# Will this change to a Trainium2 kernel pass its check?

The kernel runs 3 model parts in a row (electra, cnx2, lstm) on the 8 cores of one Trainium2 chip. It is written with Tile and Bass and kept as a source tree under src/, which a build step joins into one file. The check builds it, runs it in the instruction-level simulator with the race detector on, and compares the outputs with a reference. The source before the change passes.

## The change

~~~diff
--- a/src/cnx2/layer.py
+++ b/src/cnx2/layer.py
@@ -1,5 +1,5 @@
 from src.cnx2 import conv, ffn, finish, prepare, response
-from src.common.exchange import Mail
+from src.common.exchange import Mail, probe
 from src.common.pe import spin
 from src.electra import leave
 def run(env, s, loads):
@@ -11,6 +11,7 @@
     for b in range(2):
         conv.norm(env, s, conv.conv(env, s, b, lambda k: k % 4 if b == 0 else k))
         conv.share(env, s, h_mail)
+        probe(env, s, f"c{b}h1", (h_mail[1].arrived, h_mail[1].arrived.n))
         if b == 0:
             finish.enter(env, s)
         finish.residual(env, s, b)
@@ -23,9 +24,12 @@
             s.need(env.nc.gpsimd, "c_hall1")
             leave.share(env, s)
         ffn.up(env, s, b)
+        probe(env, s, f"c{b}up", (s.pe, s.pe.n))
         response.share(env, s, b, z_mail)
         ffn.down(env, s, b, 0, a_mail, {1: lambda: response.weigh(env, s)})
         ffn.down(env, s, b, 1, y_mail, {})
+        if b:
+            probe(env, s, f"c{b}z", (z_mail.arrived, z_mail.arrived.n))
         finish.add(env, s)
         response.factor(env, s)
         if b == 0:
--- a/src/common/constants.py
+++ b/src/common/constants.py
@@ -2,7 +2,7 @@
 from src.common.arena import BF16, F32
 PLAN = [
     ("ident", (128, 128), BF16), ("ones", (128, 128), BF16), ("mean32", (128, 128), F32), ("part", (128, 32), BF16), ("zeros", (128, 512), BF16),
-    ("half", (128, 4), F32), ("eps5", (128, 1), F32), ("eps6", (128, 1), F32), ("tiny", (128, 1), F32), ("edge", (128, 2), F32), ("edges", (128, 9), F32), ("warm", (1, 32), F32), ("hello", (1, 8), F32),
+    ("half", (128, 4), F32), ("eps5", (128, 1), F32), ("eps6", (128, 1), F32), ("tiny", (128, 1), F32), ("edge", (128, 2), F32), ("edges", (128, 9), F32), ("warm", (1, 32), F32), ("hello", (1, 8), F32), ("probe", (16, 8), F32),
 ]
 def identity(env):
     masks.make_identity(env.nc, env.arena["ident"][:])
--- a/src/common/env.py
+++ b/src/common/env.py
@@ -10,6 +10,7 @@
         self.transfers = []
         self.stream = Stream(self)
         self.warmed = 0
+        self.probes = 0
         self.pid = {}
     def read_core_index(self, queue):
         self.pid[queue] = {"sp": self.nc.sync, "act": self.nc.scalar, "pool": self.nc.gpsimd}[queue].partition_id()
--- a/src/common/exchange.py
+++ b/src/common/exchange.py
@@ -26,4 +26,13 @@
     s.need(env.nc.gpsimd, "half")
     mail.send(env, a["hello"][:].rearrange("p (r f) -> p r f", f=1), a["half"][0:1, 0:1], "repeat", "R p f -> S p R f")
     mail.close(s, ["hello"], ["half"])
+def probe(env, s, name, *marks):
+    nc, a = env.nc, env.arena
+    mail = Mail(env, f"pr_{name}")
+    i = env.probes
+    env.probes += 1
+    for line, m in marks:
+        line.hold(nc.gpsimd, m)
+    mail.send(env, a["probe"][i:i + 1, :].rearrange("p (r f) -> p r f", f=1), a["half"][i:i + 1, 0:1], "repeat", "R p f -> S p R f")
+    mail.close(s, ["probe"], ["half"])
 
--- a/src/electra/layer.py
+++ b/src/electra/layer.py
@@ -1,4 +1,5 @@
 from src.cnx2 import prepare as cnx2
+from src.common.exchange import probe
 from src.common.pe import spin
 from src.electra import attend, ffn, leave, loads, qkv, rows
 from src.lstm import prepare as lstm
@@ -13,8 +14,11 @@
     groups(s, env.nc.gpsimd, *by_pool(0))
     spin(env, s, (2, 0), 8)
     marks = rows.mix_out(env, s)
+    probe(env, s, "e0mix", *s.board["e_mixR"])
+    probe(env, s, "e1ln1", (s.dve, marks[-1]))
     spin(env, s, (2, 0), 6)
     hid = ffn.up(env, s, marks, lambda: cnx2.diagonals(env, s, 0, 3, 7))
+    probe(env, s, "e2up", (s.pe, s.pe.n))
     cnx2.cols(env, s, 1, (2, 0))
     lstm.initial(env, s, (2, 1))
     groups(s, env.nc.gpsimd, *by_pool(1))
~~~

## Review

The change adds probe calls, each one a Mail sent from the Pool engine's queue with its own name. The question here is how src/common/exchange.py defines Mail, its semaphores, its send and its close.

~~~text
$ cat -n src/common/exchange.py | sed -n '1,40p'
1	from src.common.lines import Line
2	ARRIVED = 16
3	class Mail:
4	    def __init__(self, env, name, renew=False):
5	        self.name, self.renew, self.outs = name, renew, []
6	        self.arrived = Line(env.tc, f"{name}_in", ARRIVED, fresh=True)
7	        env.transfers.append(self.arrived)
8	        self.own(env)
9	    def own(self, env):
10	        self.sent = Line(env.tc, f"{self.name}_out{len(self.outs) or ''}", env.nc.gpsimd.remote_dma_broadcast_local_sem_inc)
11	        self.outs.append(self.sent)
12	        env.transfers.append(self.sent)
13	    def send(self, env, dst, src, kind, pattern, **sizes):
14	        if self.renew and self.sent.n:
15	            self.own(env)
16	        env.nc.gpsimd.remote_dma_broadcast_einops(dst, src, self.arrived.sem, self.sent.sem, sizes=sizes or None, **{kind: pattern})
17	        self.arrived.n += ARRIVED
18	        self.sent.n += self.sent.step
19	        return self.arrived.n
20	    def close(self, s, dst, src):
21	        s.done(self.arrived, self.arrived.n, *dst)
22	        for sent in self.outs:
23	            s.done(sent, sent.n, *src)
24	def hello(env, s):
25	    a, mail = env.arena, Mail(env, "hello")
26	    s.need(env.nc.gpsimd, "half")
27	    mail.send(env, a["hello"][:].rearrange("p (r f) -> p r f", f=1), a["half"][0:1, 0:1], "repeat", "R p f -> S p R f")
28	    mail.close(s, ["hello"], ["half"])
~~~

Each Mail makes a Line named with _in and one with _out, and close records marks through s.done on the destination and source. The question here is how src/common/lines.py allocates the semaphore of a Line, and what hold does.

~~~text
$ cat -n src/common/lines.py | sed -n '1,80p'
1	from contextlib import contextmanager
2	class Line:
3	    def __init__(self, tc, name, step=1, fresh=False):
4	        self.sem, self.step, self.n, self.name = tc.alloc_semaphore(name, fresh=fresh), step, 0, name
5	    def __call__(self, inst):
6	        inst.then_inc(self.sem, self.step)
7	        self.n += self.step
8	        return self.n
9	    def hold(self, engine, mark):
10	        engine.wait_ge(self.sem, mark)
11	class Section:
12	    def __init__(self, env, done):
13	        self.env, self.done_at, self.board, self.credit = env, done, {}, {}
14	        self.pe, self.act, self.dve, self.pool = env.lines
15	    def done(self, line, mark, *names):
16	        whole = [self.env.arena[n][:] if isinstance(n, str) else self.env.arena.pair_of(n) for n in names]
17	        self.done_at.setdefault((line.sem, mark), []).extend(whole)
18	    def close_lines(self):
19	        for line in (*self.env.lines, *self.env.transfers):
20	            if line.n:
21	                self.done_at.setdefault((line.sem, line.n), [])
22	    def note(self, name, *marks):
23	        self.board[name] = marks
24	    def need(self, engine, *names):
25	        for name in names:
26	            for line, mark in self.board[name]:
27	                line.hold(engine, mark)
28	    def meet(self, *engines):
29	        for engine in engines:
30	            for line in self.env.lines:
31	                line.hold(engine, line.n)
32	    def give(self, bank, line, mark):
33	        self.credit[bank] = (line, mark)
34	    def take(self, bank):
35	        if bank in self.credit:
36	            line, mark = self.credit.pop(bank)
37	            line.hold(self.env.nc.tensor, mark)
38	        return self.env.arena.banks[bank[0]][:, bank[1], :]
39	@contextmanager
40	def section(env, name):
41	    done = {}
42	    with env.tc.tile_critical(name=name, done=done):
43	        sec = Section(env, done)
44	        yield sec
45	        sec.close_lines()
~~~

The change adds a tile named probe to the PLAN in src/common/constants.py. The question here is where PLAN and the arena are turned into memory in src/.

~~~text
$ grep -rnE 'PLAN|Arena|arena import|"half"' src
src/electra/plan.py:1:from src.common.arena import BF16, F32
src/electra/attend.py:4:from src.common.arena import BF16
src/cnx2/plan.py:2:from src.common.arena import BF16, F32
src/common/norm.py:20:    s.need(nc.gpsimd, "half")
src/common/norm.py:21:    return s.pool(nc.gpsimd.tensor_tensor(out=mv[:, 2:3], in0=mv[:, 1:2], in1=env.arena["half"][0:mv.shape[0], 0:1], op=Op.pow))
src/common/arena.py:10:class Arena:
src/common/tables.py:4:    s.need(env.nc.scalar, "half")
src/common/tables.py:5:    m = s.act(env.nc.scalar.activation(a["warm"][0:1, i:i + 1], a["half"][0:1, 2:3], func))
src/common/tables.py:6:    s.done(s.act, m, "warm", "half")
src/common/constants.py:2:from src.common.arena import BF16, F32
src/common/constants.py:3:PLAN = [
src/common/constants.py:5:    ("half", (128, 4), F32), ("eps5", (128, 1), F32), ("eps6", (128, 1), F32), ("tiny", (128, 1), F32), ("edge", (128, 2), F32), ("edges", (128, 9), F32), ("warm", (1, 32), F32), ("hello", (1, 8), F32),
src/common/constants.py:14:    s.dve(nc.vector.memset(a["half"][:, 0:2], -0.5))
src/common/constants.py:15:    s.note("half", (s.dve, s.dve(nc.vector.memset(a["half"][:, 2:4], 0.5))))
src/common/constants.py:16:    s.done(s.dve, s.dve.n, "half", "ones", "zeros", "part", "mean32", "eps5", "eps6", "tiny")
src/common/columns.py:1:from src.common.arena import BF16
src/common/env.py:1:from src.common.arena import Arena
src/common/env.py:8:        self.arena = Arena(tc.nc)
src/common/exchange.py:26:    s.need(env.nc.gpsimd, "half")
src/common/exchange.py:27:    mail.send(env, a["hello"][:].rearrange("p (r f) -> p r f", f=1), a["half"][0:1, 0:1], "repeat", "R p f -> S p R f")
src/common/exchange.py:28:    mail.close(s, ["hello"], ["half"])
src/common/map.py:3:from src.common.arena import TOTAL
src/common/map.py:7:    small = a.stack(0, constants.PLAN + cnx2.CONSTS + cnx2.SHARED + lstm.CONSTS)
src/lstm/recur.py:3:from src.common.arena import BF16
src/lstm/layer.py:10:PLAN = {
src/lstm/layer.py:43:    nc, names = env.nc, PLAN.get(i, [])
src/lstm/plan.py:1:from src.common.arena import BF16, F32
src/lstm/prepare.py:2:from src.common.arena import BF16
src/lstm/post.py:76:        s.done(s.pool, s.pool.n, "l_mv", "half")
src/build.py:3:The modules import each other as usual, by full path: "from src.common.arena import place", "from src.common import arena".
~~~

The grep showed that src/common/map.py stacks constants.PLAN first at offset 0, followed by the other small lists. The question here is what the growth of that stack by the probe tile does to the rest of the map.

~~~text
$ cat -n src/common/map.py | sed -n '1,60p'
1	from src.cnx2 import plan as cnx2
2	from src.common import constants
3	from src.common.arena import TOTAL
4	from src.electra import plan as electra
5	from src.lstm import plan as lstm
6	def place(a):
7	    small = a.stack(0, constants.PLAN + cnx2.CONSTS + cnx2.SHARED + lstm.CONSTS)
8	    weights = a.stack(small, electra.WEIGHTS)
9	    assert a.stack(small, lstm.MLP + lstm.POST_ROWS) <= weights
10	    kept = a.stack(weights, electra.KEPT + cnx2.MAIL + cnx2.KEPT)
11	    state = a.stack(kept, lstm.STATE)
12	    bridge = a.stack(state, electra.CONSTS + electra.BRIDGE)
13	    work = max(a.stack(bridge, electra.FRONT), a.stack(bridge, electra.BACK), a.stack(state, cnx2.WORK))
14	    cweights = a.stack(work, cnx2.WEIGHTS)
15	    assert a.stack(work, lstm.POST) <= cweights
16	    end = a.stack(cweights, lstm.RECUR + lstm.STORED)
17	    assert end <= TOTAL
~~~

The map calls a stack function of the arena and imports TOTAL. The question here is how src/common/arena.py sizes and limits the places.

~~~text
$ cat -n src/common/arena.py | sed -n '1,80p'
1	from concourse import mybir
2	BF16, F32 = mybir.dt.bfloat16, mybir.dt.float32
3	SIZE = {BF16: 2, F32: 4}
4	TOTAL = 212736
5	def nbytes(shape, dtype):
6	    n = SIZE[dtype]
7	    for s in shape[1:]:
8	        n *= s
9	    return -(-n // 32) * 32
10	class Arena:
11	    def __init__(self, nc):
12	        self.nc = nc
13	        self.base = -(-nc.sbuf_base // 64) * 64
14	        nc.alloc_sbuf_tensor("arena", [128, TOTAL], mybir.dt.uint8)
15	        self.at = {}
16	        self.banks = [nc.alloc_psum_tensor(f"pair{i}", [128, 2, 512], F32) for i in range(4)]
17	    def stack(self, start, plan):
18	        for name, shape, dtype in plan:
19	            t = self.nc.alloc_sbuf_tensor_at(name, list(shape), dtype, offset=self.base + start)
20	            self.at[name] = t
21	            start += nbytes(shape, dtype)
22	        assert start <= TOTAL, (plan[-1][0], start)
23	        return start
24	    def __getitem__(self, name):
25	        return self.at[name]
26	    def pair_of(self, ap):
27	        return next(b for b in self.banks if b.name == ap.tensor.name)[:]
~~~

In src/cnx2/layer.py the probe of c{b}h1 follows conv.share. The question here is how conv.share orders its sends on Pool and which engine waits precede them.

~~~text
$ cat -n src/cnx2/conv.py | sed -n '1,72p'
1	from concourse import mybir
2	from concourse.alu_op_type import AluOpType as Op
3	from src.cnx2.config import CH, HK, KT, OWN, PAD, TAPS
4	from src.common import tables
5	from src.common.pe import spin
6	from src.common.views import repeat
7	Act = mybir.ActivationFunctionType
8	HALF = HK * OWN
9	def conv(env, s, b, source):
10	    nc, a, out = env.nc, env.arena, []
11	    s.need(nc.tensor, "c_xb", f"c_diag{b}")
12	    for h in range(2):
13	        ps = s.take((0, h))[:, PAD:PAD + HALF]
14	        for i in range(HK):
15	            for j in range(TAPS):
16	                mm = nc.tensor.matmul(ps[:, OWN * i:OWN * i + OWN], lhsT=a[f"c_diag{b}"][:, KT * j + HK * h + i, :],
17	                                      rhs=a["c_xb"][:, source(HK * h + i), j:j + OWN], start=j == 0, stop=j == TAPS - 1)
18	        out.append(s.pe(mm))
19	    s.done(s.pe, s.pe.n, f"c_diag{b}", "c_xb")
20	    return out
21	def norm(env, s, conved):
22	    nc, a, pe, act, dve = env.nc, env.arena, s.pe, s.act, s.dve
23	    mean, std, rstd = a["c_mean"], a["c_std"], a["c_rstd"]
24	    us = [a.banks[0][:, h, PAD:PAD + HALF].rearrange("p (k t) -> p k t", k=HK) for h in range(2)]
25	    half = lambda name, h: a[name][:, HK * h:HK * h + HK, :]
26	    pe.hold(nc.scalar, conved[0])
27	    copied = [(act, act(nc.scalar.activation(half("c_u", 0), us[0], Act.Copy)))]
28	    pe.hold(nc.vector, conved[1])
29	    copied.append((dve, dve(nc.vector.tensor_copy(out=half("c_u", 1), in_=us[1]))))
30	    total = s.take((2, 1))[:, PAD:PAD + OWN]
31	    for h in range(2):
32	        copied[h][0].hold(nc.tensor, copied[h][1])
33	        for k in range(HK * h, HK * h + HK):
34	            mm = nc.tensor.matmul(total, lhsT=a["ones"][:], rhs=a["c_u"][:, k, :], start=k == 0, stop=k == KT - 1)
35	    m = pe(mm)
36	    spin(env, s, (1, 0), 2)
37	    pe.hold(nc.vector, m)
38	    m = dve(nc.vector.tensor_scalar(out=mean[:], in0=total, scalar1=1.0 / CH, scalar2=None, op0=Op.mult))
39	    s.give((2, 1), dve, m)
40	    dve.hold(nc.vector, m)
41	    squares = s.take((2, 0))[:, PAD:PAD + OWN]
42	    act.hold(nc.vector, copied[0][1])
43	    for h in range(2):
44	        m = dve(nc.vector.tensor_tensor(out=half("c_c", h), in0=us[h], in1=repeat(mean[:], HK), op=Op.subtract))
45	        s.give((0, h), dve, m)
46	        dve.hold(nc.scalar, m)
47	        m = act(nc.scalar.activation(half("c_sq", h), half("c_c", h), Act.Square))
48	        act.hold(nc.tensor, m)
49	        for k in range(HK * h, HK * h + HK):
50	            mm = nc.tensor.matmul(squares, lhsT=a["ones"][:], rhs=a["c_sq"][:, k, :], start=k == 0, stop=k == KT - 1)
51	    m = pe(mm)
52	    pe.hold(nc.scalar, m)
53	    m = act(nc.scalar.activation(std[:], squares, Act.Sqrt, scale=1.0 / CH, bias=a["eps6"][:]))
54	    s.give((2, 0), act, m)
55	    act.hold(nc.vector, m)
56	    m = dve(nc.vector.reciprocal(rstd[:], std[:]))
57	    dve.hold(nc.vector, m)
58	    for h in range(2):
59	        out = a[f"c_h{h}"][:].rearrange("p (k t) -> p k t", k=HK)
60	        s.note(f"c_h{h}", (dve, dve(nc.vector.tensor_tensor(out=out, in0=half("c_c", h), in1=repeat(rstd[:], HK), op=Op.mult))))
61	    tables.warm(env, s, Act.Gelu_apprx_tanh)
62	    s.done(pe, pe.n, "c_u", "c_sq")
63	    s.done(act, act.n, "c_u", "c_sq", "c_c", "c_std")
64	    s.done(dve, dve.n, "c_u", "c_mean", "c_c", "c_std", "c_rstd", "c_h0", "c_h1")
65	def share(env, s, mails):
66	    for h in range(2):
67	        s.need(env.nc.gpsimd, f"c_h{h}")
68	        m = mails[h].send(env, env.arena[f"c_hall{h}"][:], env.arena[f"c_h{h}"][:], "repeat", "R p f -> S p R f")
69	        s.note(f"c_hall{h}", (mails[h].arrived, m))
~~~

conv.share waits for c_h0 and c_h1 from the vector engine. The question here is whether PE in ffn.up of src/cnx2/ffn.py waits for Pool work that would stand behind the probe.

~~~text
$ cat -n src/cnx2/ffn.py | sed -n '1,80p'
1	from concourse import mybir
2	from concourse.alu_op_type import AluOpType as Op
3	from src.cnx2.config import COL, HK, KT, MT, OWN, PAD, POS, WIN
4	from src.common.pe import zero
5	from src.common.views import windows
6	Act = mybir.ActivationFunctionType
7	UP = ((3, 0), (3, 1), (2, 1))
8	DOWN = (((0, 0), (0, 1), (1, 0), (1, 1), (2, 0), (2, 1)), ((3, 0), (3, 1), (0, 0), (0, 1), (1, 0), (1, 1)))
9	def up(env, s, b):
10	    nc, a, pe, act, dve = env.nc, env.arena, s.pe, s.act, s.dve
11	    s.need(nc.tensor, f"c_wup{b}", "ones", "zeros")
12	    for k in range(KT if b == 0 else 0):
13	        zero(env, s.take((k // 2, k % 2)))
14	    ps = [s.take(bank)[:, PAD:PAD + POS] for bank in UP]
15	    hall = [a[f"c_hall{h}"][:].rearrange("p r (k t) -> p r k t", k=HK) for h in range(2)]
16	    def part(m, h):
17	        for i in range(HK):
18	            k = HK * h + i
19	            mm = nc.tensor.matmul(ps[m].rearrange("p (r t) -> p r t", t=OWN), lhsT=a[f"c_wup{b}"][:, k, 128 * m:128 * m + 128],
20	                                  rhs=hall[h][:, :, i, :], start=k == 0, stop=k == KT - 1)
21	        return mm
22	    s.need(nc.tensor, "c_hall0")
23	    part(0, 0)
24	    part(1, 0)
25	    s.need(nc.tensor, "c_hall1")
26	    marks = [pe(part(0, 1)), pe(part(1, 1))]
27	    part(2, 0)
28	    marks.append(pe(part(2, 1)))
29	    for m in range(MT):
30	        pe.hold(nc.scalar, marks[m])
31	        g = act(nc.scalar.activation(a["c_hid"][:, m, :], ps[m], Act.Gelu_apprx_tanh, bias=a[f"c_bup{b}"][:, m:m + 1]))
32	        s.give(UP[m], act, g)
33	        s.note(f"c_hid{m}", (act, g))
34	        act.hold(nc.vector, g)
35	        q = dve(nc.vector.scalar_tensor_tensor(out=a["c_junk"][:, m, :], in0=a["c_hid"][:, m, :], scalar=1.0, in1=a["c_hid"][:, m, :], op0=Op.mult, op1=Op.mult, accum_out=a["c_ssq"][:, m:m + 1]))
36	    s.note("c_ssq", (dve, q))
37	    s.done(pe, pe.n, "c_hall0", "c_hall1", f"c_wup{b}")
38	    s.done(act, g, f"c_bup{b}")
39	    s.done(dve, dve.n, "c_junk", "c_ssq")
40	def down(env, s, b, part, mails, hooks):
41	    nc, a, pe, act, dve = env.nc, env.arena, s.pe, s.act, s.dve
42	    w, hid, ls = a[f"c_wdown{b}"], a[("c_hid", "c_hidg")[part]], a[f"c_col{b}"][:, COL["ls"]:COL["ls"] + KT]
43	    banks, ps, evac = DOWN[part], {}, []
44	    def product(k, ms):
45	        if k not in ps:
46	            ps[k] = s.take(banks[k])
47	            if banks[k][0] == 3:
48	                for edge in (slice(0, PAD), slice(PAD + POS, 2 * PAD + POS)):
49	                    nc.tensor.matmul(ps[k][:, edge], lhsT=a["ones"][:], rhs=a["zeros"][:, 0:PAD], start=True, stop=True)
50	        for m in ms:
51	            mm = nc.tensor.matmul(ps[k][:, PAD:PAD + POS], lhsT=w[:, m, 128 * k:128 * k + 128], rhs=hid[:, m, :], start=m == 0, stop=m == MT - 1)
52	        return mm
53	    if part == 0:
54	        env.stream.hold(nc.tensor, f"c_wdown{b}")
55	        for m in (0, 1):
56	            s.need(nc.tensor, f"c_hid{m}")
57	            for k in range(KT - 1):
58	                product(k, [m])
59	        s.need(nc.tensor, "c_hid2")
60	    else:
61	        s.need(nc.tensor, f"c_hidg{MT - 1}")
62	    for e in (nc.scalar, nc.vector):
63	        for mail in mails:
64	            mail.sent.hold(e, mail.sent.n)
65	    for k in range(KT):
66	        mark = pe(product(k, range(MT) if part or k == KT - 1 else [MT - 1]))
67	        src = windows(ps[k], 0, OWN, 8, WIN)
68	        dst = a["c_send"][:, 2 * part + k // HK, :, :].rearrange("p s (k t) -> p s k t", k=HK)[:, :, k % HK, :]
69	        if k % 2 == 0:
70	            pe.hold(nc.scalar, mark)
71	            evac.append((act, act(nc.scalar.activation(dst, src, Act.Copy, scale=ls[:, k:k + 1]))))
72	        else:
73	            pe.hold(nc.vector, mark)
74	            evac.append((dve, dve(nc.vector.tensor_scalar_mul(dst, src, ls[:, k:k + 1]))))
75	        s.give(banks[k], *evac[k])
76	        if k in hooks:
77	            hooks[k]()
78	        if k % HK == HK - 1:
79	            h = k // HK
80	            for line, m in evac[-2:]:
~~~

The stack rounds to 32 bytes and asserts TOTAL of 212736. The map stacks several lists and adds 32 bytes for probe at the end of constants.PLAN. The question here is what bytes src/cnx2/plan.py adds to the stack.

~~~text
$ cat -n src/cnx2/plan.py | sed -n '1,45p'
1	from src.cnx2.config import CH, COLS, HK, KT, MT, OWN, POS, TAPS, WIN
2	from src.common.arena import BF16, F32
3	WEIGHTS = [(f"c_{n}{b}", s, BF16) for b in range(2) for n, s in (
4	    ("wup", (128, KT, 384)), ("wdown", (128, MT, CH)), ("diag", (128, TAPS * KT, 128)))]
5	CONSTS = [(f"c_{n}{b}", s, d) for b in range(2) for n, s, d in (
6	    ("stage", (COLS, 128), BF16), ("col", (128, COLS), F32), ("colb", (128, COLS), BF16), ("bup", (128, MT), F32), ("lsb", (128, KT), F32))]
7	SHARED = [("c_xb", (128, KT, WIN), BF16)]
8	WORK = [
9	    ("c_x", (128, KT, WIN), F32), ("c_u", (128, KT, OWN), BF16), ("c_sq", (128, KT, OWN), BF16), ("c_c", (128, KT, OWN), F32),
10	    ("c_mean", (128, OWN), F32), ("c_std", (128, OWN), F32), ("c_rstd", (128, OWN), F32),
11	    ("c_h0", (128, HK * OWN), BF16), ("c_h1", (128, HK * OWN), BF16), ("c_hid", (128, MT, POS), BF16), ("c_junk", (128, MT, POS), BF16),
12	    ("c_ssq", (128, 4), F32), ("c_size", (128, 3), F32), ("c_sizes", (128, 8, 3), F32), ("c_gs", (128, 4), F32), ("c_den", (128, 4), F32),
13	    ("c_junk2", (128, 24), F32),
14	    ("c_send", (128, 4, 8, HK * WIN), BF16), ("c_recv", (128, 4, 8, HK * WIN), BF16), ("c_hidg", (128, MT, POS), BF16),
15	]
16	MAIL = [("c_hall0", (128, 8, HK * OWN), BF16), ("c_hall1", (128, 8, HK * OWN), BF16)]
17	KEPT = [("c_y1", (128, 2, HK * OWN), BF16), ("y1all", (128, 2, 8, HK * OWN), BF16), ("y1t", (128, KT, POS), BF16)]
~~~

The map ends with lstm.RECUR and lstm.STORED on top of cnx2.WEIGHTS. The question here is what bytes src/lstm/plan.py adds to the stack.

~~~text
$ cat -n src/lstm/plan.py | sed -n '1,50p'
1	from src.common.arena import BF16, F32
2	from src.lstm.config import BATCH, H, MID, ROWS, SLOTS, STEPS, UNITS, V
3	RECUR = [("l_win", (128, SLOTS, 4, UNITS), BF16), ("l_wback", (128, SLOTS, 4, UNITS), BF16)]
4	MLP = [("l_wmup", (128, SLOTS, MID), BF16), ("l_wmdown", (128, 3, H), BF16), ("l_wo", (128, SLOTS, UNITS), BF16)]
5	CONSTS = [
6	    ("l_bin", (128, 4, UNITS), BF16), ("l_bo", (128, UNITS), BF16), ("l_bmd", (128, UNITS), BF16), ("l_stage", (27, 128), BF16),
7	    ("l_col", (128, 27), F32), ("l_colb", (128, 27), BF16), ("l_bmup", (128, 3), F32),
8	]
9	STATE = [
10	    ("l_h0", (BATCH, H), BF16), ("l_h0p", (BATCH, H), BF16), ("l_c0", (128, V), BF16), ("l_hT", (128, STEPS + 1, SLOTS * BATCH), BF16),
11	    ("l_if", (128, 2, 2 * V), F32), ("l_o", (128, 2, V), F32), ("l_gc", (128, 2 * V), F32), ("l_m", (128, 2 * V), F32), ("l_tc", (128, V), F32),
12	    ("l_h", (128, V), BF16), ("l_hs", (V, 2, 128), BF16),
13	]
14	POST_ROWS = [
15	    ("l_y1r", (128, 3, 768), BF16), ("l_tr", (128, SLOTS, ROWS), BF16), ("l_xall", (128, 2, 8, UNITS), BF16), ("l_nT", (128, 2, SLOTS, ROWS), BF16),
16	]
17	POST = [
18	    ("l_xres", (128, 2, UNITS), F32), ("l_xo", (128, 3, UNITS), F32), ("l_xs", (128, UNITS), BF16),
19	    ("l_st", (128, 6), F32), ("l_stall", (128, 2, 8, 6), F32), ("l_mv", (128, 2, 8), F32), ("l_nx", (128, H), BF16),
20	    ("l_hid", (128, 3, ROWS), BF16), ("l_psend", (128, H), BF16), ("l_precv", (128, 3, 8, UNITS), BF16),
21	    ("l_own", (128, UNITS), BF16), ("l_out2", (128, 8, UNITS), BF16),
22	]
23	STORED = [(f"l_out{g}", (128, 8, UNITS), BF16) for g in range(2)]
~~~

The question here is the whole of the lists in src/electra/plan.py, for the sum of the stack.

~~~text
$ cat -n src/electra/plan.py | sed -n '1,30p'
1	from src.common.arena import BF16, F32
2	from src.electra.config import D, E, HEADS, KEEP
3	WEIGHTS = [
4	    ("e_wqk", (128, 4, 128), BF16), ("e_wv", (128, 4, 64), BF16), ("e_wo", (64, HEADS, D), BF16),
5	    ("e_wup", (128, 4, 2048), BF16), ("e_wdown", (128, 16, D), BF16),
6	    ("e_brow", (128, 2048), BF16),
7	]
8	CONSTS = [
9	    ("e_bqk", (128, 1), BF16), ("e_bqk32", (128, 1), F32), ("e_bv", (64, 1), BF16), ("e_bv32", (64, 1), F32),
10	    ("e_vec", (KEEP, 6, D), BF16),
11	    ("e_res", (KEEP, D), BF16), ("e_stage", (16, 128), BF16), ("col_a", (128, 16), F32),
12	]
13	BRIDGE = [
14	    ("e_mixT", (64, 648), BF16), ("e_mixR", (64, HEADS, KEEP), BF16), ("e_x1", (KEEP, D), F32), ("e_bias", (KEEP, D), F32), ("e_mv", (KEEP, 8), F32),
15	]
16	FRONT = [
17	    ("e_x", (128, 5, D), BF16), ("e_xT", (128, 4, 640), BF16), ("e_qT", (64, 640), BF16), ("e_kT", (64, 640), BF16),
18	    ("e_v", (128, 5, E), BF16), ("e_p", (128, 2, 640), BF16), ("e_pT", (128, 2, 5, 128), BF16), ("e_max", (128, 8), F32), ("e_sum", (128, 8), F32),
19	]
20	BACK = [
21	    ("e_t", (KEEP, D), F32), ("e_stats", (KEEP, 24), F32), ("e_nx", (KEEP, D), BF16),
22	    ("e_nT", (128, 4, KEEP), BF16), ("e_hid", (128, 16, KEEP), BF16),
23	]
24	KEPT = [("e_y0", (KEEP, D), BF16), ("e_y0all", (KEEP, HEADS, D), BF16)]
~~~

The plans gave shapes in terms of constants that were not all printed. The question here is the values of COLS, H, UNITS, SLOTS, STEPS, BATCH and V.

~~~text
$ grep -rnE '^(POS|OWN|KT|HK|PAD|COLS?|H|V|BATCH|STEPS|UNITS|SLOTS|ROWS|MID|RING|TAPS|CORES|NAMES)\b.*=|^[A-Z]+, .* = |COLS =' src
src/electra/config.py:1:ROWS, D, HEADS, E, FF = 640, 512, 8, 64, 2048
src/electra/config.py:2:CORES = 8
src/cnx2/config.py:1:POS, CH, HID = 384, 768, 3072
src/cnx2/config.py:2:OWN, HALO = 48, 3
src/cnx2/config.py:4:KT, MT = CH // 128, 3
src/cnx2/config.py:5:TAPS = 7
src/cnx2/config.py:6:EPS, GRN_EPS = 1e-6, 1e-6
src/cnx2/config.py:7:COL = {"taps": 0, "g": 42, "b": 48, "ls": 54, "b_down": 60, "b_up": 66, "grn": 69}
src/cnx2/config.py:8:COLS = 72
src/cnx2/config.py:9:HK = KT // 2
src/cnx2/config.py:10:PAD = HALO
src/common/stream.py:1:RING = 16
src/lstm/config.py:1:STEPS, BATCH, H = 12, 32, 1536
src/lstm/config.py:2:UNITS, CT, V = 192, 4, 48
src/lstm/config.py:3:SLOTS = 12
src/lstm/config.py:5:MID = 384
src/lstm/config.py:7:ROWS = GROUP * BATCH
~~~

The e2up probe makes Pool wait for PE up to the end of ffn.up in the electra layer. The question here is whether PE in that function waits for Pool work or loads placed behind the probe.

~~~text
$ cat -n src/electra/ffn.py | sed -n '1,60p'
1	from concourse import mybir
2	from concourse.alu_op_type import AluOpType as Op
3	from src.common import tables
4	from src.common.pe import transpose
5	from src.electra.config import D, KEEP
6	from src.electra.rows import normalize
7	Act = mybir.ActivationFunctionType
8	HALF = D // 2
9	GROUP = 4
10	BANKS = ((3, 0), (3, 1), (1, 0), (1, 1))
11	def up(env, s, marks, beside):
12	    nc, a, ident, col, pe, act, dve = env.nc, env.arena, env.arena["ident"], env.arena["col_a"], s.pe, s.act, s.dve
13	    evac = []
14	    s.need(nc.scalar, "col_a")
15	    for k in range(4):
16	        bank = (1 + k // 2, k % 2)
17	        ps = s.take(bank)[:, 0:KEEP]
18	        dve.hold(nc.tensor, marks[k])
19	        m = pe(transpose(env, ps, a["e_nx"][:, 128 * k:128 * k + 128], ident[0:KEEP, 0:KEEP]))
20	        if k % 2:
21	            pe.hold(nc.scalar, m)
22	            evac.append((act, act(nc.scalar.activation(a["e_nT"][:, k, :], ps, Act.Identity, bias=col[:, 4 + k:5 + k], scale=col[:, k:k + 1]))))
23	        else:
24	            pe.hold(nc.vector, m)
25	            evac.append((dve, dve(nc.vector.tensor_scalar(out=a["e_nT"][:, k, :], in0=ps, scalar1=col[:, k:k + 1], scalar2=col[:, 4 + k:5 + k], op0=Op.mult, op1=Op.add))))
26	        s.give(bank, *evac[k])
27	    tables.warm(env, s, Act.Gelu_apprx_tanh)
28	    beside()
29	    for line, m in evac:
30	        line.hold(nc.tensor, m)
31	    env.stream.hold(nc.tensor, "e_brow")
32	    done = []
33	    for g in range(4):
34	        bank = s.take(BANKS[g])
35	        env.stream.hold(nc.tensor, "e_wup", first=g + 1)
36	        for i in range(GROUP):
37	            m, ps = GROUP * g + i, bank[:, 128 * i:128 * i + KEEP]
38	            nc.tensor.matmul(ps, lhsT=a["e_brow"][:, 128 * m:128 * m + 128], rhs=a["ones"][:, 0:KEEP], start=True, stop=False)
39	            for k in range(4):
40	                mm = nc.tensor.matmul(ps, lhsT=a["e_wup"][:, k, 128 * m:128 * m + 128], rhs=a["e_nT"][:, k, :], start=False, stop=k == 3)
41	        mark = pe(mm)
42	        pe.hold(nc.scalar, mark)
43	        src = bank.rearrange("p (i c) -> p i c", i=GROUP)[:, :, 0:KEEP]
44	        done.append(act(nc.scalar.activation(a["e_hid"][:, GROUP * g:GROUP * g + GROUP, :], src, Act.Gelu_apprx_tanh)))
45	        s.give(BANKS[g], act, done[g])
46	    tables.warm(env, s, Act.Sqrt)
47	    s.done(pe, pe.n, "e_wup", "e_brow", "e_nT")
48	    s.done(act, act.n, "e_nT")
49	    s.done(dve, dve.n, "e_nT")
50	    return done
51	def down(env, s, hid):
52	    nc, a, vec, pe, pool = env.nc, env.arena, env.arena["e_vec"], s.pe, s.pool
53	    parts = []
54	    for half in range(2):
55	        env.stream.hold(nc.tensor, "e_wdown", first=half + 1)
56	        ps = s.take((0, half))[0:KEEP, 0:HALF]
57	        for k in range(16):
58	            if half == 0 and k % GROUP == 0:
59	                s.act.hold(nc.tensor, hid[k // GROUP])
60	            mm = nc.tensor.matmul(ps, lhsT=a["e_hid"][:, k, :], rhs=a["e_wdown"][:, k, HALF * half:HALF * half + HALF], start=k == 0, stop=k == 15)
~~~

The budget of semaphore ids stays open. Memory is closed by the sum from the plans: the end is 212640 before and 212672 after, under TOTAL 212736. The question here is whether the changed kernel passes the check with the added Pool waits and semaphores.

## Verdict

1. The change adds eight one-word broadcasts from Pool: three in electra, five in cnx2. They use rows 0 to 7 of the 16-row tile probe, one column per sending core.
2. Memory: the lists total small 7488, weights 54080, kept 77696, state 96640, work 129696, cweights 169632, end 212640. probe adds 32, giving 212672, and TOTAL is 212736 (arena.py line 4). Closed.
3. Source: half is set in constants.py lines 14 and 15. hello makes Pool wait for it (exchange.py line 26). Each probe has its own row and semaphores. Closed.
4. Blocking: conv.share sends both halves before the c0h1 and c1h1 waits. PE in cnx2 ffn.up waits for c_hall0 and c_hall1, sent earlier. In up of electra/ffn.py the holds printed for PE take dve, act and load marks; beside() (cnx2.diagonals) was not opened. A deadlock is unlikely.
5. Counts: h_mail[1] is used again in the second block. The Pool wait at c0h1 stands ahead of that core's a and y sends, whose data the peers likely need before their next h send. finish.py and the send that fills z were not read. Likely ordered.
6. The heaviest risk is the budget of semaphores, 16 more ids with 8 fresh. The kernel's range was not printed. It stays open but likely fits. The kernel likely passes.

Forecast: passes.

## The check

~~~text
tile_stack_electra_cnx2_lstm.py: 41 modules, 1612 lines
Relative error of output 0 in the simulator: 4.167e-03
Relative error of output 1 in the simulator: 5.071e-03
Relative error of output 2 in the simulator: 5.989e-03
1 passed
~~~

## What the pass rests on

The changed kernel passed, with relative errors 4.167e-03, 5.071e-03 and 5.989e-03, which leaves the budget of ids unmeasured but sufficient. Each probe has its own row of the tile. The search here is of docs/, for lines on the order of DMAs of one queue or ring.

~~~text
$ grep -rnE '(FIFO|in order|ordered|out of order|race detector).*(DMA|ring|queue)|(DMA|ring|queue).*(FIFO|in order|out of order|race detector)' docs
(library or docs, not printed)
~~~

The send that the z probe of the second block waits for is in response.py, which was not read before the verdict. The question here is which waits stand before the z send on Pool and who reads the result.

~~~text
$ cat -n src/cnx2/response.py | sed -n '1,40p'
1	from concourse import mybir
2	from concourse.alu_op_type import AluOpType as Op
3	from src.cnx2.config import COL, GRN_EPS, MT, PAD
4	from src.common import tables
5	Act = mybir.ActivationFunctionType
6	def share(env, s, b, mail):
7	    nc, a = env.nc, env.arena
8	    s.need(nc.gpsimd, "c_ssq")
9	    s.note("c_sizes", (mail.arrived, mail.send(env, a["c_sizes"][:], a["c_ssq"][:, 0:MT], "repeat", "R p f -> S p R f")))
10	    tables.warm(env, s, Act.Sqrt)
11	    s.need(nc.scalar, "c_ssq", "tiny")
12	    m = s.act(nc.scalar.activation(a["c_size"][:], a["c_ssq"][:, 0:MT], Act.Sqrt, bias=a["tiny"][:]))
13	    s.act.hold(nc.gpsimd, m)
14	    gs = s.pool(nc.gpsimd.tensor_tensor(out=a["c_gs"][:, 0:MT], in0=a["c_size"][:], in1=a[f"c_col{b}"][:, COL["grn"]:COL["grn"] + MT], op=Op.mult))
15	    s.note("c_gs", (s.pool, gs))
16	    s.done(s.act, m, "c_size", "c_ssq", "tiny")
17	    s.done(s.pool, gs, "c_gs", "c_size", f"c_col{b}")
18	def weigh(env, s):
19	    nc, a, dve = env.nc, env.arena, s.dve
20	    s.need(nc.vector, "c_gs", "c_hid2")
21	    for m in range(MT):
22	        s.note(f"c_hidg{m}", (dve, dve(nc.vector.tensor_scalar_mul(a["c_hidg"][:, m, :], a["c_hid"][:, m, :], a["c_gs"][:, m:m + 1]))))
23	    s.done(dve, dve.n, "c_hid", "c_gs", "c_hidg")
24	def factor(env, s):
25	    nc, a, pe, act, dve = env.nc, env.arena, s.pe, s.act, s.dve
26	    bank, den = s.take((0, 0))[:, PAD:PAD + 24], a["c_den"]
27	    s.need(nc.scalar, "c_sizes")
28	    m = act(nc.scalar.activation(a["c_sizes"][:], a["c_sizes"][:], Act.Sqrt, bias=a["tiny"][:]))
29	    act.hold(nc.tensor, m)
30	    m = pe(nc.tensor.matmul(bank, lhsT=a["mean32"][:], rhs=a["c_sizes"][:].rearrange("p r m -> p (r m)"), start=True, stop=True))
31	    pe.hold(nc.vector, m)
32	    m = dve(nc.vector.tensor_scalar(out=a["c_junk2"][:], in0=bank, scalar1=1.0, scalar2=GRN_EPS, op0=Op.mult, op1=Op.add, accum_out=den[:, 0:1]))
33	    s.give((0, 0), dve, m)
34	    dve.hold(nc.vector, m)
35	    s.note("c_factor", (dve, dve(nc.vector.reciprocal(den[:, 1:2], den[:, 0:1]))))
36	    s.done(pe, pe.n, "c_sizes", "mean32")
37	    s.done(act, act.n, "c_sizes")
38	    s.done(dve, dve.n, "c_junk2", "c_den")
~~~

response.py line 8 shows Pool waits for c_ssq before the z send. The question here is whether the row counter alone keeps two probe writes on different bytes.

The line env.probes += 1 in probe gives each broadcast its own row i of the tile probe, and so its own bytes on the receiving cores. No wait between two probes covers the landing of the earlier one: the hold takes marks of other mails or of an engine line, and close only adds marks to the section's done map. Without the counter all eight probes write row 0, and each core writes the same four bytes of each receiver again. The check should fail with a race of two writes to probe.

~~~diff
--- a/src/common/exchange.py
+++ b/src/common/exchange.py
@@ -30,7 +30,6 @@
     nc, a = env.nc, env.arena
     mail = Mail(env, f"pr_{name}")
     i = env.probes
-    env.probes += 1
     for line, m in marks:
         line.hold(nc.gpsimd, m)
     mail.send(env, a["probe"][i:i + 1, :].rearrange("p (r f) -> p r f", f=1), a["half"][i:i + 1, 0:1], "repeat", "R p f -> S p R f")
~~~

Data race: the race detector likely raises RaceCondition in the simulator on the bytes of probe row 0, between two remote broadcasts from one sender, likely the e0mix and e1ln1 probes; the build itself likely succeeds.

~~~text
tile_stack_electra_cnx2_lstm.py: 41 modules, 1611 lines
E   concourse.bass_interp.WorkerRaceCondition: Worker process crashed during simulation: 2 (exit code 1), 3 (exit code 1), 4 (exit code 1), 5 (exit code 1), 6 (exit code 1), 7 (exit code 1), 8 (exit code 1)
E   Worker 2 raised bass_rust.RaceCondition: Multi-core race on timed_kernel/probe_109: prior op issued by core 1, current op issued by core 1 (detected on core 1)
E   WRITE(timed_kernel/probe_109) without proper synchronization with prior op WRITE(timed_kernel/probe_109) that updates pr_e0mix_in to 2, but this WRITE only waited on pr_e0mix_in >= 0.
E   Prior Instruction I-698 :  PL RemoteDMABroadcastHostgenTriggerAnt wait:S[e_mix_in]>=32 out=[dt.float32@timed_kernel/probe_109_set:[[8, 1], [1, 8]]] in=[dt.float32@timed_kernel/half_101_set:[[4, 1], [1, 1]]] contiguous_bytes=4 remote_sem=133 remote_sem_name=pr_e0mix_in local_sem_update=SyncUpdate(sync_type='semaphore', id=134, ant_name='pr_e0mix_out', update_mode='sem-add-imm', update_value=16, update_reg=None) src_stride_d=0 src_stride_i=0 src_stride_j=0 dst_stride_s=4 dst_stride_i=0 dst_stride_j=0 dim_i=1 dim_j=1 dst_shared=False cce=0 cce_dtype=0 replica_group_size=8 port_peer_only=False  layer=timed_kernel
E   Current Instruction I-700 :  PL RemoteDMABroadcastHostgenTriggerAnt wait:S[dve]>=54 out=[dt.float32@timed_kernel/probe_109_set:[[8, 1], [1, 8]]] in=[dt.float32@timed_kernel/half_101_set:[[4, 1], [1, 1]]] contiguous_bytes=4 remote_sem=135 remote_sem_name=pr_e1ln1_in local_sem_update=SyncUpdate(sync_type='semaphore', id=136, ant_name='pr_e1ln1_out', update_mode='sem-add-imm', update_value=16, update_reg=None) src_stride_d=0 src_stride_i=0 src_stride_j=0 dst_stride_s=4 dst_stride_i=0 dst_stride_j=0 dim_i=1 dim_j=1 dst_shared=False cce=0 cce_dtype=0 replica_group_size=8 port_peer_only=False  layer=timed_kernel
E   Prior WRITE AP: PhysicalAccessPattern(ap=[[8, 1], [1, 1]], offset=1, dtype=dt.float32, dynamic_ap_info=None, memref='timed_kernel/probe_109', memsetref='timed_kernel/probe_109_set', shape_register=None, bass_ap=None)
E   Current WRITE AP: PhysicalAccessPattern(ap=[[8, 1], [1, 1]], offset=1, dtype=dt.float32, dynamic_ap_info=None, memref='timed_kernel/probe_109', memsetref='timed_kernel/probe_109_set', shape_register=None, bass_ap=None)
E   Shadow view of prior WRITE:398
E   Shadow view of current WRITE:398
E   Prior Instruction Traceback:
E     File "test_sim_stack_electra_cnx2_lstm.py", line 1161, in test_tile_stack_electra_cnx2_lstm
E       _rtest()
E     File "test_sim_stack_electra_cnx2_lstm.py", line 867, in test_tile_stack_electra_cnx2_lstm
E       _ret = tile_stack_electra_cnx2_lstm_kernel(tc, ins, outs)
E     File "src/main.py:13, in tile_stack_electra_cnx2_lstm_kernel
E       schedule__run(common_env__Env(tc, ins, outs))
E     File "src/schedule.py:29, in schedule__run
E       electra_layer__run(env, s, cnx2_loads__small(env, 0),
E     File "src/electra/layer.py:17, in electra_layer__run
E       common_exchange__probe(env, s, "e0mix", *s.board["e_mixR"])
E     File "src/common/exchange.py:35, in common_exchange__probe
E       mail.send(env, a["probe"][i:i + 1, :].rearrange("p (r f) -> p r f", f=1), a["half"][i:i + 1, 0:1], "repeat", "R p f -> S p R f")
E     File "src/common/exchange.py:16, in send
E       env.nc.gpsimd.remote_dma_broadcast_einops(dst, src, self.arrived.sem, self.sent.sem, sizes=sizes or None, **{kind: pattern})
E     File "concourse/bass.py", line 830, in remote_dma_broadcast_einops
E   Current Instruction Traceback:
E     File "test_sim_stack_electra_cnx2_lstm.py", line 1161, in test_tile_stack_electra_cnx2_lstm
E       _rtest()
E     File "test_sim_stack_electra_cnx2_lstm.py", line 867, in test_tile_stack_electra_cnx2_lstm
E       _ret = tile_stack_electra_cnx2_lstm_kernel(tc, ins, outs)
E     File "src/main.py:13, in tile_stack_electra_cnx2_lstm_kernel
E       schedule__run(common_env__Env(tc, ins, outs))
E     File "src/schedule.py:29, in schedule__run
E       electra_layer__run(env, s, cnx2_loads__small(env, 0),
E     File "src/electra/layer.py:18, in electra_layer__run
E       common_exchange__probe(env, s, "e1ln1", (s.dve, marks[-1]))
E     File "src/common/exchange.py:35, in common_exchange__probe
E       mail.send(env, a["probe"][i:i + 1, :].rearrange("p (r f) -> p r f", f=1), a["half"][i:i + 1, 0:1], "repeat", "R p f -> S p R f")
E     File "src/common/exchange.py:16, in send
...
E     File "concourse/bass.py", line 830, in remote_dma_broadcast_einops
E   caused by RuntimeError: in instruction I-700: OpDebugInfo(OpDebugInfoData { op_name: None, tensorizer_id: None, filename: Some("tile_stack_electra_cnx2_lstm.py"), lineno: Some(291), bass_funcname: Some("common_exchange__Mail.send"), kernel_name: Some("test_tile_stack_electra_cnx2_lstm:timed_kernel"), 
E   (The other workers' errors are in this exception's `raised`, and on stderr.)
1 failed
~~~

## Why

In src/common/exchange.py, probe writes row i of the tile probe, and env.probes += 1 moves each later broadcast to the next row. With that line the changed kernel passed. With just that line removed, the simulator raised RaceCondition: core 1's e0mix write to probe updates pr_e0mix_in to 2, and its e1ln1 write to the same bytes had waited only on pr_e0mix_in >= 0. The Pool wait on dve >= 54 did not order the two writes. The runs isolate the separate rows, but not the added Pool waits, the semaphore budget or the fit of 212672 bytes under TOTAL 212736. In these runs, probe broadcasts with separate rows held, and probe broadcasts from one core to one row, with no wait for the earlier arrival between them, raced.

Read before the verdict: src/common/exchange.py:1-40, src/common/lines.py:1-80, src/common/map.py:1-60, src/common/arena.py:1-80, src/cnx2/conv.py:1-72, src/cnx2/ffn.py:1-80, src/cnx2/plan.py:1-45, src/lstm/plan.py:1-50, src/electra/plan.py:1-30, src/electra/ffn.py:1-60.
